# Will this change to a Trainium2 kernel pass its check?

The kernel runs 3 model parts in a row (pythia1b, helium, granmoe) on the 8 cores of one Trainium2 chip. It is written with Tile and Bass and kept as a source tree under src/, which a build step joins into one file. The check builds it, runs it in the instruction-level simulator with the race detector on, and compares the outputs with a reference. The source before the change passes.

## The change

~~~diff
--- a/src/granmoe/plan.py
+++ b/src/granmoe/plan.py
@@ -12,7 +12,7 @@
         self.angle_row = a("tail", 4992, "g_angle_row", [1, 64], BF, (0, 6))
         self.w_o = a("mlp", 36864, "g_w_o", [P, 1024], BF, (8, 10))
         self.keys = [a("hm", 3072 * j, f"g_keys{j}", [P, 24, 64], BF, (8, 9)) for j in range(3)]
-        self.v = [a("early", 32768 + 3072 * j, f"g_v{j}", [P, 24, 64], BF, (9, 10)) for j in range(3)]
+        self.v = [a("early", 20608 + 3072 * j, f"g_v{j}", [P, 24, 64], BF, (9, 10)) for j in range(3)]
         self.kt = a("early", 0, "g_kt", [P, PAIRS, KEYS], BF, (9, 10))
         self.y1 = a("small", 0, "g_y1", [P, K, ROWS], BF, (0, 11))
         self.sq = a("early", 14720, "g_sq", [P, K, ROWS], BF, (10, 10))
--- a/src/pythia1b/plan.py
+++ b/src/pythia1b/plan.py
@@ -48,7 +48,7 @@
         self.y = [a("late", 6144 + 3072 * j, f"y{j}", [P, 8, HALF], BF, (0, 10)) for j in range(2)]
         self.own = [[a("small", 6144 + 768 * (1 - h) + 384 * j, f"own{h}{j}", [P, HALF], BF, (5, 11)) for j in range(2)] for h in range(2)]
         self.seen = a("const", 1824, "seen", [1, 16], BF, (0, 1))
-        self.acc = [a("early", 24576, "acc0", [P, 4, HALF], F32, (10, 10)), a("early", 56320, "acc1", [P, 4, HALF], F32, (6, 6))]
+        self.acc = [a("early", 29824, "acc0", [P, 4, HALF], F32, (10, 10)), a("early", 56320, "acc1", [P, 4, HALF], F32, (6, 6))]
         self.rows = [[a("mlp", 16384 + 4096 * j, f"rows0{j}", [Q, 2, 8, P], BF, (10, 11)) for j in range(2)], a("small", 8448, "rows1", [Q, 2, 1, 256], BF, (6, 11))]
         self.late_rows = k.nc.dram_tensor("late_rows", [Q, 2, 8, 256], BF)
 
--- a/src/schedule.py
+++ b/src/schedule.py
@@ -51,7 +51,7 @@
 def attention_and_late_rows(k):
     p = k.py
     with Section(k) as s:
-        k.stream.run(s, helium_load.gate_up(k, 0))
+        k.stream.run(s, helium_load.gate_up(k, 0) + granmoe_load.projections(k) + helium_load.gate_up(k, 1))
         rest = scores.emit(k, s)
         up.tiles(k, s, LATE, (0,))
         project.turn_values(k, s)
@@ -84,7 +84,6 @@
         up.tiles(k, s, EARLY, (1, 2))
         fold.tile_on_dve(k, s, LATE, 1)
         up.tiles(k, s, EARLY, (3, 4))
-        k.stream.run(s, granmoe_load.projections(k))
     for j in range(2):
         k.x.gather_tiles(p.y[j][:], p.own[LATE][j][:])
 def helium(k):
@@ -92,8 +91,6 @@
     with Section(k) as s:
         last = [(f, *up.product(k, s, EARLY, f)) for f in (5, 6, 7)]
         up.finish(k, s, EARLY, *last[0])
-        wait(k.nc.sync, k.mark["hid", EARLY, 5])
-        k.stream.run(s, helium_load.gate_up(k, 1))
         gains = helium_norm.gains(k, s, 0)
         for one in last[1:]:
             up.finish(k, s, EARLY, *one)
@@ -106,15 +103,13 @@
         for f, made in enumerate(first):
             gate.finish(k, s, f, *made, root)
         gate.tiles(k, s, (3,), root)
+        k.stream.run(s, helium_load.down(k) + granmoe_load.output(k) + granmoe_load.cache(k, "k"))
     rows.send(k, p.late_rows, p.rows[LATE])
     with Section(k) as s:
         gate.tiles(k, s, (4, 5, 6), root)
         keys.pad(k, s)
-        k.stream.run(s, helium_load.down(k))
-        k.stream.run(s, granmoe_load.output(k))
-        k.stream.run(s, granmoe_load.cache(k, "k"))
+        k.stream.run(s, granmoe_load.cache(k, "v"))
     with Section(k) as s:
-        k.stream.run(s, granmoe_load.cache(k, "v"))
         helium_down.tiles(k, s, range(8))
     k.x.scatter_parts(k.he.recv[0][:], k.he.part[0][:])
     with Section(k) as s:
~~~

## Review

The change moves weight streams earlier in src/schedule.py and shifts the tiles g_v and acc0 in the early region. The first question is what the sections and order of src/schedule.py are before the change.

~~~text
$ cat -n src/schedule.py | sed -n '1,80p'
1	from src.common import rows, setup, warm
2	from src.common.exchange import Exchange
3	from src.common.kernel import Kernel
4	from src.common.names import ACT, ENG
5	from src.common.order import Section, wait
6	from src.granmoe import keys, load as granmoe_load, mix as granmoe_mix, norm as granmoe_norm, output, project as granmoe_project
7	from src.granmoe import rotation, scores as granmoe_scores
8	from src.granmoe.plan import Plan as GranmoePlan
9	from src.helium import down as helium_down, fold as helium_fold, gate, load as helium_load, norm as helium_norm
10	from src.helium.config import LAST
11	from src.helium.plan import Plan as HeliumPlan
12	from src.pythia1b import down, fold, load, mix, norm, project, scores, tables, up
13	from src.pythia1b.config import EARLY, LATE
14	from src.pythia1b.plan import Plan as PythiaPlan
15	EVEN, ODD = range(0, 16, 2), range(1, 16, 2)
16	def run(tc, ins, outs):
17	    k = Kernel(tc, ins, outs)
18	    setup.place(k)
19	    k.py, k.he, k.gr = PythiaPlan(k), HeliumPlan(k), GranmoePlan(k)
20	    targets = [*k.py.recv[LATE], *k.py.recv[EARLY], *k.py.y, k.gr.y1, *k.he.recv, k.gr.recv, k.he.rows, *k.py.rows[EARLY]]
21	    with tc.manual_schedule():
22	        setup.early(k)
23	        first_loads(k)
24	        k.x = Exchange(k, [t[:] for t in targets] + [k.py.late_rows[:, :, :, :]], 17)
25	        first_rows(k)
26	        attention_and_late_rows(k)
27	        late_exchange(k)
28	        helium(k)
29	        granmoe(k)
30	        ends(k)
31	        k.x.close()
32	    k.arena.close()
33	def first_loads(k):
34	    with Section(k) as s:
35	        load.rows(k, s)
36	        k.nc.scalar.preload_act_table(ACT.Sqrt)
37	        k.stream.batch(s, k.small[5], load.angles(k) + granmoe_load.angles(k), k.nc.scalar)
38	        k.stream.batch(s, k.small[0], k.vectors[0].loads(), k.nc.sync)
39	        k.stream.batch(s, k.small[1], k.vectors[1].loads(), k.nc.sync)
40	        wait(k.nc.gpsimd, k.mark["x", 2])
41	        s.frees(k.pool.up(k.nc.gpsimd.memset(k.py.seen[:], 0.0)), k.py.seen)
42	def first_rows(k):
43	    load.own_columns(k)
44	    with Section(k) as s:
45	        for name, marks in zip(("w_k", "w_q", "w_v"), (k.stream.run(s, w) for w in load.projections(k))):
46	            for i, mark in enumerate(marks):
47	                k.mark[name, i] = mark
48	        k.stream.run(s, load.weights(k))
49	        vectors, more = norm.emit(k, s)
50	        project.emit(k, s, vectors, more)
51	def attention_and_late_rows(k):
52	    p = k.py
53	    with Section(k) as s:
54	        k.stream.run(s, helium_load.gate_up(k, 0))
55	        rest = scores.emit(k, s)
56	        up.tiles(k, s, LATE, (0,))
57	        project.turn_values(k, s)
58	        for one in rest:
59	            scores.divide(k, s, *one)
60	        up.tiles(k, s, LATE, (1, 2))
61	        mix.turn(k, s, LATE)
62	        up.tiles(k, s, LATE, (3,))
63	        mix.values(k, s, LATE)
64	        up.tiles(k, s, LATE, (4,))
65	        mix.turn(k, s, EARLY)
66	        up.tiles(k, s, LATE, (5,))
67	        mix.values(k, s, EARLY)
68	        up.tiles(k, s, LATE, (6, 7))
69	        s.frees(k.mark["scores"], p.q, p.k)
70	    with Section(k) as s:
71	        tables.residual(k, s)
72	        rotation.spread(k, s)
73	    rotation.emit(k)
74	    for j, which in enumerate((EVEN, ODD)):
75	        with Section(k) as s:
76	            down.tiles(k, s, LATE, which)
77	        k.x.scatter_parts(p.recv[LATE][j][:], p.part[LATE][j][:])
78	def late_exchange(k):
79	    p = k.py
80	    with Section(k) as s:
~~~

Lines 51 to 69 show gate_up 0 streamed at the head of attention_and_late_rows, where the change adds projections and gate_up 1. What follows in late_exchange, helium and granmoe, and where is each later load placed?

~~~text
$ cat -n src/schedule.py | sed -n '78,157p'
78	def late_exchange(k):
79	    p = k.py
80	    with Section(k) as s:
81	        up.tiles(k, s, EARLY, (0,))
82	        wait(k.nc.vector, k.mark["hid", EARLY, 0])
83	        fold.tile_on_dve(k, s, LATE, 0)
84	        up.tiles(k, s, EARLY, (1, 2))
85	        fold.tile_on_dve(k, s, LATE, 1)
86	        up.tiles(k, s, EARLY, (3, 4))
87	        k.stream.run(s, granmoe_load.projections(k))
88	    for j in range(2):
89	        k.x.gather_tiles(p.y[j][:], p.own[LATE][j][:])
90	def helium(k):
91	    p = k.py
92	    with Section(k) as s:
93	        last = [(f, *up.product(k, s, EARLY, f)) for f in (5, 6, 7)]
94	        up.finish(k, s, EARLY, *last[0])
95	        wait(k.nc.sync, k.mark["hid", EARLY, 5])
96	        k.stream.run(s, helium_load.gate_up(k, 1))
97	        gains = helium_norm.gains(k, s, 0)
98	        for one in last[1:]:
99	            up.finish(k, s, EARLY, *one)
100	        k.nc.scalar.preload_act_table(ACT.Sqrt)
101	        gains += helium_norm.gains(k, s, 1)
102	        total = helium_norm.squares(k, s)
103	        first = [gate.first_products(k, s, gains), *(gate.products(k, s, f) for f in (1, 2))]
104	        rows.turn(k, s, p.own[LATE], (0, 1), p.rows[LATE], p.rows[LATE][:, :, 0])
105	        root = helium_norm.root(k, s, total)
106	        for f, made in enumerate(first):
107	            gate.finish(k, s, f, *made, root)
108	        gate.tiles(k, s, (3,), root)
109	    rows.send(k, p.late_rows, p.rows[LATE])
110	    with Section(k) as s:
111	        gate.tiles(k, s, (4, 5, 6), root)
112	        keys.pad(k, s)
113	        k.stream.run(s, helium_load.down(k))
114	        k.stream.run(s, granmoe_load.output(k))
115	        k.stream.run(s, granmoe_load.cache(k, "k"))
116	    with Section(k) as s:
117	        k.stream.run(s, granmoe_load.cache(k, "v"))
118	        helium_down.tiles(k, s, range(8))
119	    k.x.scatter_parts(k.he.recv[0][:], k.he.part[0][:])
120	    with Section(k) as s:
121	        helium_down.tiles(k, s, range(8, 16))
122	        output.zeros(k, s)
123	def granmoe(k):
124	    p, he = k.py, k.he
125	    with Section(k) as s:
126	        down.tiles(k, s, EARLY, EVEN[:2])
127	        helium_fold.tile(k, s, 0)
128	    k.x.send(k.gr.y1[:], he.own[0][:, LAST], repeat="R p t -> S p R t")
129	    k.x.scatter_parts(he.recv[1][:], he.part[1][:])
130	    with Section(k) as s:
131	        k.nc.scalar.preload_act_table(ACT.Sqrt)
132	        down.tiles(k, s, EARLY, EVEN[2:6])
133	        h, squared = granmoe_norm.rows(k, s)
134	        root = granmoe_norm.root(k, s, squared)
135	        there = granmoe_project.emit(k, s, h, root)
136	        down.tiles(k, s, EARLY, EVEN[6:])
137	    k.x.scatter_parts(p.recv[EARLY][0][:], p.part[EARLY][0][:])
138	    with Section(k) as s:
139	        new, _ = granmoe_project.turn(k, s, there)
140	        down.tiles(k, s, EARLY, ODD[:2])
141	        folded = helium_fold.tile_on_dve(k, s, 1)
142	        down.tiles(k, s, EARLY, ODD[2:4])
143	        rows.turn(k, s, he.own, (0, 1), he.rows, he.rows[:, :, :, 0], folded)
144	        helium_fold.arrived(k, s)
145	    rows.send_tiles(k, he.rows)
146	    with Section(k) as s:
147	        down.tiles(k, s, EARLY, ODD[4:])
148	        folded = fold.tile_on_dve(k, s, EARLY, 0)
149	    k.x.scatter_parts(p.recv[EARLY][1][:], p.part[EARLY][1][:])
150	    with Section(k) as s:
151	        turned = keys.pairs(k, s, range(12))
152	        wait(k.nc.sync, turned[5])
153	        rows.turn(k, s, p.own[EARLY], (0,), p.rows[EARLY][0], p.rows[EARLY][0][:, :, 0], folded)
154	        there = granmoe_scores.emit(k, s, turned)
155	        there = granmoe_mix.turn(k, s, there)
156	    rows.send(k, p.rows[EARLY][0], p.rows[EARLY][0])
157	    out = k.outs[0]
~~~

Lines 87, 95, 96 and 113 to 117 show where the six moved streams stood, with a wait on hid EARLY 5 ahead of gate_up 1. Which regions, offsets and phase ranges do the tiles of src/pythia1b/plan.py have?

~~~text
$ cat -n src/pythia1b/plan.py | sed -n '1,70p'
1	from src.common.names import BF, F32, P
2	from src.pythia1b.config import FF_TILES, HALF, K, Q, ROWS
3	class Plan:
4	    def __init__(self, k):
5	        a = k.arena.place
6	        self.w_k = a("early", 0, "w_k", [P, K, 256], BF, (0, 2))
7	        self.w_q = a("early", 8192, "w_q", [P, K, 256], BF, (0, 2))
8	        self.w_v = a("early", 16384, "w_v", [P, K, 256], BF, (0, 2))
9	        self.x = [a("early", 24576 + 4096 * i, f"x{i}", [P, 2048], BF, (0, 1)) for i in range(3)]
10	        self.xt = a("early", 36864, "xt", [P, K, ROWS], BF, (1, 2))
11	        self.ha = a("early", 49152, "ha", [P, K, ROWS + 2], BF, (1, 2))
12	        self.hm = a("hm", 0, "hm", [P, K, ROWS + 2], BF, (1, 6))
13	        self.w_o = a("mlp", 0, "w_o", [P, 2, 2048], BF, (0, 10))
14	        self.w_up = [a("mlp", 8192 * (1 + i), f"w_up{i}", [P, 4, 1024], BF, (0, 6)) for i in range(4)]
15	        self.w_down = [a("mlp", 8192 * (5 + i), f"w_down{i}", [P, 2, 2048], BF, (0, 10)) for i in range(4)]
16	        self.stats = a("att", 14208, "stats", [P, 2, 4, 6], F32, (1, 2))
17	        self.sums = a("att", 14400, "sums", [P, 2], F32, (1, 2))
18	        self.junk = a("att", 5376, "junk", [P, 2048], BF, (1, 1))
19	        self.mv = a("att", 14496, "mv", [P, 2, 3], F32, (1, 2))
20	        self.var = a("att", 14528, "var", [P, 2, 2], F32, (1, 2))
21	        self.split = a("att", 14560, "split", [P, 2, 2, 3], BF, (1, 2))
22	        self.mean = a("part", 6144, "mean_bc", [P, ROWS], F32, (2, 8))
23	        self.root = a("part", 7680, "root_bc", [P, ROWS], F32, (2, 8))
24	        self.tmp = [a("part", 9216 + 1536 * i, f"tmp{i}", [P, ROWS], F32, (2, 2)) for i in range(2)]
25	        self.pre = [a("part", 9216 + 768 * i, f"pre{i}", [P, HALF], F32, (3, 8)) for i in range(4)]
26	        self.folded = a("const", 1632, "folded", [P, 14, 2], F32, (2, 6))
27	        self.up_bias = a("const", 1760, "up_bias", [P, FF_TILES, 2], F32, (2, 6))
28	        self.soft = a("const", 1536, "soft", [Q, 4, 4], F32, (3, 4))
29	        self.bias = a("const", 1600, "bias_od", [P, 2], F32, (0, 11))
30	        self.xc = a("att", 2304, "xc", [P, 3, 256], BF, (1, 6))
31	        self.angle_rows = a("att", 1536, "angle_rows", [Q, 2, P], BF, (0, 1))
32	        self.angles = a("part", 2048, "angles", [Q, 4, 4, 32], BF, (0, 2))
33	        self.xct = a("att", 0, "xct", [P, 2, ROWS], BF, (0, 11))
34	        self.cos = a("att", 3840, "cos", [64, ROWS], BF, (0, 2))
35	        self.sin = a("att", 4608, "sin", [64, ROWS], BF, (0, 2))
36	        self.k = a("att", 5376, "k", [P, 2, ROWS], BF, (2, 4))
37	        self.q = a("att", 6912, "q", [P, 2, ROWS], BF, (2, 4))
38	        self.v = a("att", 8448, "v", [P, 3, 256], BF, (2, 4))
39	        self.vt = a("part", 0, "vt", [P, 2, ROWS], BF, (2, 4))
40	        self.turn = a("att", 9984, "turn", [64, 2, ROWS], F32, (2, 2))
41	        self.p = [a("att", 9984 + 768 * i, f"p{i}", [Q, ROWS], BF, (3, 4)) for i in range(4)]
42	        self.pt = [a("att", 3840, "pt_early", [P, 2, HALF], BF, (4, 4)), a("att", 13056, "pt_late", [P, 3, HALF], BF, (4, 4))]
43	        self.mix = [a("att", 1536, "mix_early", [P, 2, HALF], BF, (4, 10)), a("att", 4608, "mix_late", [P, 2, HALF], BF, (4, 5))]
44	        self.hid = [[a("hid", 3072 * (1 - h) + 384 * f, f"hid{h}{f}", [P, HALF], BF, (4, 5) if h else (6, 10)) for f in range(FF_TILES)] for h in range(2)]
45	        self.part = [[a("part", 3072 * j, f"part{h}{j}", [P, 8, HALF], BF, (5, 6) if h else (10, 11)) for j in range(2)] for h in range(2)]
46	        self.recv = [None, [a("late", 3072 * j, f"recv1{j}", [P, 8, HALF], BF, (0, 6)) for j in range(2)]]
47	        self.recv[0] = [a(*at, f"recv0{j}", [P, 8, HALF], BF, life) for j, (at, life) in enumerate(((("att", 2304), (7, 11)), (("mlp", 24576), (10, 11))))]
48	        self.y = [a("late", 6144 + 3072 * j, f"y{j}", [P, 8, HALF], BF, (0, 10)) for j in range(2)]
49	        self.own = [[a("small", 6144 + 768 * (1 - h) + 384 * j, f"own{h}{j}", [P, HALF], BF, (5, 11)) for j in range(2)] for h in range(2)]
50	        self.seen = a("const", 1824, "seen", [1, 16], BF, (0, 1))
51	        self.acc = [a("early", 24576, "acc0", [P, 4, HALF], F32, (10, 10)), a("early", 56320, "acc1", [P, 4, HALF], F32, (6, 6))]
52	        self.rows = [[a("mlp", 16384 + 4096 * j, f"rows0{j}", [Q, 2, 8, P], BF, (10, 11)) for j in range(2)], a("small", 8448, "rows1", [Q, 2, 1, 256], BF, (6, 11))]
53	        self.late_rows = k.nc.dram_tensor("late_rows", [Q, 2, 8, 256], BF)
~~~

Pythia w_up lives at mlp 8192 on and hm to phase 6. Which regions, offsets and phase ranges do the tiles of src/granmoe/plan.py have, among them g_v at the old place 32768?

~~~text
$ cat -n src/granmoe/plan.py | sed -n '1,50p'
1	from src.common.names import BF, F32, P
2	from src.granmoe.config import K, KEYS, PAIRS, ROWS
3	class Plan:
4	    def __init__(self, k):
5	        a = k.arena.place
6	        self.w_q = a("tail", 0, "g_w_q", [P, K, P], BF, (0, 10))
7	        self.w_kv = a("tail", 2048, "g_w_kv", [P, K, P], BF, (0, 10))
8	        self.rot = a("tail", 4096, "g_rot", [P, 3, P], BF, (0, 10))
9	        self.sel = a("small", 384, "g_sel", [P, 2, P], BF, (0, 6))
10	        self.swp = a("small", 896, "g_swp", [P, 2, P], BF, (0, 6))
11	        self.angles = a("tail", 4864, "g_angles", [P, 64], BF, (5, 6))
12	        self.angle_row = a("tail", 4992, "g_angle_row", [1, 64], BF, (0, 6))
13	        self.w_o = a("mlp", 36864, "g_w_o", [P, 1024], BF, (8, 10))
14	        self.keys = [a("hm", 3072 * j, f"g_keys{j}", [P, 24, 64], BF, (8, 9)) for j in range(3)]
15	        self.v = [a("early", 32768 + 3072 * j, f"g_v{j}", [P, 24, 64], BF, (9, 10)) for j in range(3)]
16	        self.kt = a("early", 0, "g_kt", [P, PAIRS, KEYS], BF, (9, 10))
17	        self.y1 = a("small", 0, "g_y1", [P, K, ROWS], BF, (0, 11))
18	        self.sq = a("early", 14720, "g_sq", [P, K, ROWS], BF, (10, 10))
19	        self.h = a("early", 15104, "g_h", [P, K, ROWS], BF, (10, 10))
20	        self.root = a("early", 15488, "g_root", [P, ROWS], F32, (10, 10))
21	        self.qkv = a("early", 15584, "g_qkv", [P, 2, ROWS], BF, (10, 10))
22	        self.qb = a("early", 15680, "g_qb", [P, PAIRS * 52], BF, (10, 10))
23	        self.vn = a("early", 16928, "g_vn", [ROWS, 64], BF, (10, 10))
24	        self.p = a("early", 17056, "g_p", [48, KEYS], BF, (10, 10))
25	        self.pt = a("early", 17728, "g_pt", [P, 3, 48], BF, (10, 10))
26	        self.mix = a("early", 18016, "g_mix", [P, ROWS], BF, (10, 10))
27	        self.y2 = a("early", 18112, "g_y2", [P, K, ROWS], BF, (11, 11))
28	        self.rows = a("early", 18496, "g_rows", [ROWS, 1024], BF, (11, 11))
29	        self.soft = a("early", 20544, "g_soft", [48, 4], F32, (10, 10))
30	        self.recv = a("small", 3072, "g_recv", [P, 8, 192], BF, (0, 11))
~~~

Which lines of src/helium/plan.py place tiles, and in which regions and phase ranges, so that overlaps can be worked out?

~~~text
$ grep -rnE . src/helium/plan.py
1:from src.common.names import BF, F32, P
2:from src.helium.config import FF, K, PARTS, ROWS
3:class Plan:
4:    def __init__(self, k):
5:        a = k.arena.place
6:        self.w_gate = [a("early", at, f"w_gate{i}", [P, K, PARTS[i][1]], BF, (3, 8)) for i, at in enumerate((0, 32768))]
7:        self.w_up = [a("early", at, f"h_w_up{i}", [P, K, PARTS[i][1]], BF, (3, 8)) for i, at in enumerate((16384, 44544))]
8:        self.w_down = [a("mlp", 8192 * (1 + i), f"h_w_down{i}", [P, 2, 2048], BF, (8, 9)) for i in range(3)]
9:        self.w_down.append(a("mlp", 32768, "h_w_down3", [P, 1, 2048], BF, (8, 9)))
10:        self.g = [a("early", 56320 + 768 * i, f"g{i}", [P, ROWS], F32, (8, 8)) for i in range(2)]
11:        self.u = [a("early", 57856 + 768 * i, f"u{i}", [P, ROWS], F32, (8, 8)) for i in range(2)]
12:        self.root = a("early", 59392, "root", [P, ROWS], F32, (8, 8))
13:        self.sq = [a("att", 11520 + 1536 * i, f"sq{i}", [P, 4, ROWS], BF, (8, 8)) for i in range(2)]
14:        self.acc = [a("part", 0 + 1536 * i, f"h_acc{i}", [P, 2, ROWS], F32, (8, 8)) for i in range(2)]
15:        self.sums = a("small", 11008, "h_sums", [P, ROWS], BF, (8, 8))
16:        self.seen = a("small", 9472, "h_seen", [1, 16], BF, (10, 10))
17:        self.h = [a("att", 5376 + 3072 * j, f"h{j}", [P, 8, ROWS], BF, (8, 8)) for j in range(2)]
18:        self.hid = [a("hid", 384 * f, f"h_hid{f}", [P, ROWS], BF, (8, 9)) for f in range(len(FF))]
19:        self.part = [a("part", 6144 + 3072 * j, f"h_part{j}", [P, 8, ROWS], BF, (9, 10)) for j in range(2)]
20:        self.recv = [a("late", 3072 * j, f"h_recv{j}", [P, 8, ROWS], BF, (9, 11)) for j in range(2)]
21:        self.own = [a("small", 7680 + 384 * j, f"h_own{j}", [P, ROWS], BF, (10, 11)) for j in range(2)]
22:        self.rows = a("mlp", 8192, "h_rows", [96, 2, 2, 8, P], BF, (10, 11))
~~~

The helium plan puts h_w_up0 at early 16384 and w_gate1 at early 32768, both live to 8; the new g_v at 20608 and acc0 at 29824 start between these two offsets. Which lines define the arena and the streams that place and guard them?

~~~text
$ grep -rnE 'class |def ' src/common
src/common/evacuate.py:3:def copy(k, engine, bank, ready, out, in_):
src/common/evacuate.py:10:def add_column(k, engine, bank, ready, out, in_, column):
src/common/evacuate.py:17:def add_tensor(k, bank, ready, out, in_, other, column=None):
src/common/evacuate.py:26:def add_then_scale(k, bank, ready, out, in_, column, factor):
src/common/transpose.py:2:def into(k, bank, pairs, rows, *marks):
src/common/warm.py:3:def fill(k, s, n):
src/common/arena.py:15:class Arena:
src/common/arena.py:16:    def __init__(self, nc):
src/common/arena.py:26:    def close(self):
src/common/arena.py:28:    def place(self, region, at, name, shape, dtype, phases):
src/common/banks.py:2:class Bank:
src/common/banks.py:3:    def __init__(self, nc, i):
src/common/banks.py:8:class Banks:
src/common/banks.py:9:    def __init__(self, nc):
src/common/banks.py:12:    def next(self, section):
src/common/stream.py:3:class Stream:
src/common/stream.py:4:    def __init__(self, k):
src/common/stream.py:9:    def load(self, s, tensor, dst, src, queue=None):
src/common/stream.py:17:    def batch(self, s, count, loads, queue):
src/common/stream.py:22:    def run(self, s, loads):
src/common/order.py:1:class Count:
src/common/order.py:2:    def __init__(self, tc, name):
src/common/order.py:7:    def up(self, inst, after=None, by=1):
src/common/order.py:13:def flat(marks):
src/common/order.py:19:def wait(engine, *marks):
src/common/order.py:25:class Section:
src/common/order.py:26:    def __init__(self, k):
src/common/order.py:28:    def __enter__(self):
src/common/order.py:37:    def frees(self, mark, *tensors):
src/common/order.py:43:    def __exit__(self, *exc):
src/common/constants.py:2:def identity(nc, t):
src/common/constants.py:6:def causal_mask(nc, t, rows):
src/common/constants.py:9:def swap_matrix(nc, t, half):
src/common/setup.py:5:def place(k):
src/common/setup.py:13:def early(k):
src/common/setup.py:22:def eps_column(k, eps):
src/common/setup.py:25:def column(k, name, i):
src/common/setup.py:29:def columns(k, name, n):
src/common/rows.py:4:def turn(k, s, own, which, rows, out, *marks):
src/common/rows.py:13:def send(k, dst, src):
(67 lines in all)
~~~

The definitions stand in src/common/arena.py, stream.py and order.py. What does src/common/stream.py count and wait for in load, batch and run, and on which queue does it issue?

~~~text
$ cat -n src/common/stream.py | sed -n '1,45p'
1	from src.common.order import Count, wait
2	LANES = 8
3	class Stream:
4	    def __init__(self, k):
5	        self.nc = k.nc
6	        self.lanes = [Count(k.tc, f"lane{i}") for i in range(LANES)]
7	        self.last = [None] * LANES
8	        self.turn = 0
9	    def load(self, s, tensor, dst, src, queue=None):
10	        i = self.turn % LANES
11	        self.turn += 1
12	        queue = queue or self.nc.sync
13	        wait(queue, self.last[i])
14	        self.last[i] = self.lanes[i].up(queue.dma_start(out=dst, in_=src), by=16)
15	        s.frees(self.last[i], tensor)
16	        return self.last[i]
17	    def batch(self, s, count, loads, queue):
18	        for _, dst, src in loads:
19	            mark = count.up(queue.dma_start(out=dst, in_=src), by=16)
20	        s.frees(mark, *(tensor for tensor, _, _ in loads))
21	        return mark
22	    def run(self, s, loads):
23	        return [self.load(s, tensor, dst, src) for tensor, dst, src in loads]
~~~

Stream.load waits for its lane's last DMA. What does a Section in src/common/order.py wait for on entry and on exit, and what does frees release?

~~~text
$ cat -n src/common/order.py | sed -n '1,70p'
1	class Count:
2	    def __init__(self, tc, name):
3	        self.name, self.sem = name, tc.alloc_semaphore(name)
4	        self.n = 0
5	        self.entry = 0
6	        self.seen = {}
7	    def up(self, inst, after=None, by=1):
8	        if after is not None and after[1] > after[0].entry:
9	            inst.wait_op(after[0].sem, after[1] - after[0].entry, "sem-ge")
10	        inst.then_inc(self.sem, by)
11	        self.n += by
12	        return self, self.n
13	def flat(marks):
14	    for mark in marks:
15	        if isinstance(mark, list):
16	            yield from flat(mark)
17	        elif mark is not None:
18	            yield mark
19	def wait(engine, *marks):
20	    for mark in flat(marks):
21	        count, value = mark
22	        if value > count.entry and value > count.seen.get(engine, 0):
23	            engine.wait_ge(count.sem, value - count.entry)
24	            count.seen[engine] = value
25	class Section:
26	    def __init__(self, k):
27	        self.k, self.done, self.last, self.constants = k, {}, {}, {}
28	    def __enter__(self):
29	        for count in self.k.counts:
30	            count.entry = count.n
31	            count.seen = {}
32	        self.guard = self.k.tc.tile_critical(done=self.done)
33	        self.guard.__enter__()
34	        self.banks = {}
35	        self.k.section = self
36	        return self
37	    def frees(self, mark, *tensors):
38	        count, value = mark
39	        assert value > count.entry, "a mark from before this section"
40	        for t in tensors:
41	            before = self.last.get((t.name, count.name))
42	            self.last[t.name, count.name] = (count, max(value, before[1] if before else 0), t)
43	    def __exit__(self, *exc):
44	        if exc[0] is None:
45	            for bank in self.banks.values():
46	                for mark in flat([bank.free]):
47	                    if mark[1] > mark[0].entry:
48	                        self.frees(mark, bank.tensor)
49	            for count, value, t in self.last.values():
50	                self.done.setdefault((count.sem, value - count.entry), []).append(t[:])
51	            for count in self.k.counts:
52	                if count.n > count.entry:
53	                    self.done.setdefault((count.sem, count.n - count.entry), [])
54	            if self.done:
55	                self.done[next(iter(self.done))].extend(t[:] for t in self.constants.values())
56	            self.k.section = None
57	        return self.guard.__exit__(*exc)
~~~

Section adds no wait between two instructions inside itself. What does up.product read for EARLY tiles 5 to 7?

~~~text
$ cat -n src/pythia1b/up.py | sed -n '1,60p'
1	from src.common import matmul
2	from src.common.names import ACT, ALU, P
3	from src.common.order import wait
4	from src.pythia1b import norm
5	from src.pythia1b.config import HALF, K, LATE, columns
6	def product(k, s, half, f):
7	    p = k.py
8	    bank = k.banks.next(s)
9	    first = columns(half).start
10	    n = HALF + 2 if half == LATE else HALF
11	    pairs = [(p.w_up[c // 4][:, c % 4, f * P:(f + 1) * P], p.hm[:, c, first:first + n]) for c in range(K)]
12	    done = matmul.group(k, bank, bank.f[:, 0:n], pairs)
13	    s.frees(done, p.hm, *p.w_up)
14	    return bank, done
15	def finish(k, s, half, f, bank, done):
16	    nc, p = k.nc, k.py
17	    pre, kept, m = p.pre[f % 4], p.folded[:, 6 + f, :], None
18	    if half == LATE:
19	        wait(nc.vector, done)
20	        m = k.dve.up(nc.vector.tensor_tensor(out=kept, in0=bank.f[:, HALF:HALF + 2], in1=p.up_bias[:, f, :], op=ALU.add))
21	        s.frees(m, p.up_bias)
22	    m = norm.centre(k, bank, done, HALF, columns(half), pre, kept[:, 0:1], m, k.mark.get(("pre", f % 4)))
23	    wait(nc.scalar, m)
24	    there = k.act.up(nc.scalar.activation(out=p.hid[half][f][:], in_=pre[:], func=ACT.Gelu_apprx_tanh, bias=kept[:, 1:2], scale=1.0))
25	    k.mark["hid", half, f] = k.mark["pre", f % 4] = there
26	    s.frees(there, p.hid[half][f], pre, p.folded)
27	    s.frees(m, p.mean, p.root, p.folded)
28	def tiles(k, s, half, which):
29	    for f in which:
30	        finish(k, s, half, f, *product(k, s, half, f))
~~~

up.product reads p.w_up and p.hm on the PE. Which marks and engines do gate.products, gate.finish and gate.tiles of src/helium/gate.py use, and do they put any wait on the sync queue?

~~~text
$ cat -n src/helium/gate.py | sed -n '1,75p'
1	from src.common.names import ACT, ALU, P
2	from src.common.order import wait
3	from src.helium.config import FF, K, ROWS
4	ORDER = [2 * r + j for j in range(2) for r in range(8)]
5	def step(k, w, f, out, i):
6	    nc, p, n, c = k.nc, k.he, FF[f], ORDER[i]
7	    weights = w[f // 4][:, c, f % 4 * P:f % 4 * P + n]
8	    return nc.tensor.matmul(out, lhsT=weights, rhs=p.h[c % 2][:, c // 2, :], start=i == 0, stop=i == K - 1)
9	def products(k, s, f):
10	    nc, p, n = k.nc, k.he, FF[f]
11	    bank = k.banks.next(s)
12	    wait(nc.tensor, bank.free)
13	    outs = [bank.f[0:n, 0:ROWS], bank.f[0:n, ROWS:2 * ROWS]]
14	    for w, out in zip((p.w_gate, p.w_up), outs):
15	        for i in range(K):
16	            inst = step(k, w, f, out, i)
17	    done = k.pe.up(inst)
18	    s.frees(done, p.w_gate[f // 4], p.w_up[f // 4], *p.h)
19	    return (bank, bank), outs, done
20	def first_products(k, s, gains):
21	    nc, p = k.nc, k.he
22	    banks = [k.banks.next(s) for _ in range(2)]
23	    wait(nc.tensor, *(bank.free for bank in banks))
24	    outs = [bank.f[:, 0:ROWS] for bank in banks]
25	    for i in range(K):
26	        wait(nc.tensor, gains[i])
27	        for w, out in zip((p.w_gate, p.w_up), outs):
28	            inst = step(k, w, 0, out, i)
29	    return banks, outs, k.pe.up(inst)
30	def finish(k, s, f, banks, outs, done, root):
31	    nc, p, n = k.nc, k.he, FF[f]
32	    g, u = p.g[f % 2], p.u[f % 2]
33	    wait(nc.vector, done, root, k.mark.get(("g", f % 2)))
34	    banks[0].free = k.dve.up(nc.vector.tensor_tensor(out=g[0:n], in0=outs[0], in1=p.root[0:n], op=ALU.mult))
35	    wait(nc.scalar, banks[0].free)
36	    b = k.act.up(nc.scalar.activation(out=g[0:n], in_=g[0:n], func=ACT.Silu))
37	    banks[1].free = k.dve.up(nc.vector.tensor_tensor(out=u[0:n], in0=outs[1], in1=p.root[0:n], op=ALU.mult))
38	    wait(nc.vector, b, banks[1].free)
39	    there = k.dve.up(nc.vector.tensor_tensor(out=p.hid[f][0:n], in0=g[0:n], in1=u[0:n], op=ALU.mult))
40	    k.mark["g", f % 2] = there
41	    s.frees(there, p.hid[f], g, u, p.root)
42	    s.frees(b, g)
43	def tiles(k, s, which, root):
44	    for f in which:
45	        finish(k, s, f, *products(k, s, f), root)
~~~

gate.py puts no wait on sync. Which tiles do projections, output and cache of src/granmoe/load.py fill?

~~~text
$ cat -n src/granmoe/load.py | sed -n '1,60p'
1	from src.common.names import P
2	from src.granmoe.config import TILES
3	def tiles(ap):
4	    return ap.rearrange("(k p) n -> p k n", p=P)
5	def angles(k):
6	    t = k.gr.angle_row
7	    return [(t, t[:, 32 * i:32 * i + 32], k.ins[name][0:1, :]) for i, name in enumerate(("granmoe_cos", "granmoe_sin"))]
8	def projections(k):
9	    p = k.gr
10	    return [(p.w_q, p.w_q[:], tiles(k.ins["granmoe_w_q"][:, :])),
11	            (p.w_kv, p.w_kv[:, :, 0:64], tiles(k.ins["granmoe_w_k"][:, :])),
12	            (p.w_kv, p.w_kv[:, :, 64:128], tiles(k.ins["granmoe_w_v"][:, :]))]
13	def cache(k, which):
14	    tensors = k.gr.keys if which == "k" else k.gr.v
15	    src = k.ins[f"granmoe_{which}_past"]
16	    return [(tensors[j], tensors[j][0:n], src[:, 0, P * j:P * j + n, :].rearrange("b p e -> p b e")) for j, n in TILES]
17	def output(k):
18	    return [(k.gr.w_o, k.gr.w_o[:], k.ins["granmoe_w_o"][:, :])]
~~~

down and cache k overwrite w_up and hm bytes. Which lines of src wait on nc.sync or issue on it, so that an order of the sync queue behind up.product 5 to 7 could be found?

~~~text
$ grep -rnE 'nc\.sync|\bsync\b' src
src/schedule.py:38:        k.stream.batch(s, k.small[0], k.vectors[0].loads(), k.nc.sync)
src/schedule.py:39:        k.stream.batch(s, k.small[1], k.vectors[1].loads(), k.nc.sync)
src/schedule.py:95:        wait(k.nc.sync, k.mark["hid", EARLY, 5])
src/schedule.py:152:        wait(k.nc.sync, turned[5])
src/schedule.py:158:    rows.store(k, [ENG.SP], [(k.nc.sync, p.rows[LATE][:, :, 0], out[192:384, 0:256]),
src/schedule.py:159:                            (k.nc.sync, p.late_rows[:, :, 1:8].rearrange("p t r f -> p t (r f)"), out[192:384, 256:])])
src/schedule.py:174:    rows.store(k, [ENG.SP], [(k.nc.sync, k.he.rows[:].rearrange("p t j r f -> p t (j r f)"), k.outs[1][:, :]),
src/schedule.py:175:                            *rows.halves([k.nc.sync] * 2, p.rows[EARLY], k.outs[0][0:192, :])])
src/common/stream.py:12:        queue = queue or self.nc.sync
src/granmoe/project.py:28:    wait(nc.sync, vbank.free)
~~~

The nc.sync grep showed no line of helium's first section naming sync besides line 95. The open part was the reads of w_up and hm beside the moved streams. Does the check find the race of the sync DMAs with up.product 5 to 7?

## Verdict

1. The change streams down, output and cache k in helium's first section, gate_up 1 and projections in attention, cache v with gate tiles 4 to 6, and moves g_v and acc0.
2. Closed: g_v ends at 20608 + 9216 = 29824, where acc0 begins and ends at 32896. h_w_up0 serves tiles 0 to 3 (gate.py 7), in the section before cache v.
3. Fires: schedule.py 93 issues up.product EARLY 5 to 7 in helium's first section. up.py 11 reads all w_up (mlp 8192 to 40960) and hm. The same section now streams h_w_down (mlp 8192 on), g_w_o (36864) and g_keys (hm 0 on). Before, the streams stood in the next section, behind the done value of w_up and hm (up.py 13).
4. Section adds no wait between two instructions inside itself. The deleted line 95 was a wait on sync in the section; Stream.load waits for its lane, and gate.py gives sync nothing.
5. Unordered DMA writes against PE reads: data race.

Forecast: data race.

## The check

~~~text
tile_stack_pythia1b_helium_granmoe.py: 49 modules, 1496 lines
E   concourse.bass_interp.WorkerRaceCondition: Worker process crashed during simulation: 1 (exit code 1), 2 (exit code 1), 3 (exit code 1), 4 (exit code 1), 5 (exit code 1), 6 (exit code 1), 7 (exit code 1), 8 (exit code 1)
E   Worker 1 raised bass_rust.RaceCondition: Single-core race (core 0)
E   WRITE(timed_kernel/h_w_down0_198) without proper synchronization with prior op READ(timed_kernel/w_up0_113) which is PE instruction #623, but this WRITE is only synchronized with PE instructions through #622. The current op is SDMA packets on HWDGE queue of SP (qSPDynamicHW) engines 0,1,2,3,4,5,6,7,8,9,10,11,12,13,14,15 (#44 on engine 0).
E   Prior Instruction I-1566 :  PE Matmult wait:S[act]>=47 out=[dt.float32@bank1_set:[[512, 128], [1, 192]]] in=[dt.bfloat16@timed_kernel/hm_111_set:[[6176, 128], [1, 192]], dt.bfloat16@timed_kernel/w_up0_113_set+640:[[4096, 128], [1, 128]]] start_tensor_calc=True stop_tensor_calc=False tile_size=(128, 128) tile_position=(0, 0)  layer=timed_kernel
E   Current Instruction I-1854 :  SP DMACopy wait:S[pe]>=64 out=[dt.bfloat16@timed_kernel/h_w_down0_198_set:[[4096, 128], [2048, 2], [1, 2048]]] in=[dt.bfloat16@helium_w_down_set:[[2048, 128], [262144, 2], [1, 2048]]] queue=qSPDynamicHW mode=Copy oob_is_err=True cce_op=AluOpType.bypass single_packet=False ant_dge_precooked=True  update:S[lane0]+=16 layer=timed_kernel
E   Prior READ AP: PhysicalAccessPattern(ap=[[4096, 128], [1, 128]], offset=640, dtype=dt.bfloat16, dynamic_ap_info=None, memref='timed_kernel/w_up0_113', memsetref='timed_kernel/w_up0_113_set', shape_register=None, bass_ap=None)
E   Current WRITE AP: PhysicalAccessPattern(ap=[[4096, 128], [2048, 2], [1, 2048]], offset=0, dtype=dt.bfloat16, dynamic_ap_info=None, memref='timed_kernel/h_w_down0_198', memsetref='timed_kernel/h_w_down0_198_set', shape_register=None, bass_ap=None)
E   Shadow view of prior READ:721
E   Shadow view of current WRITE:1031
E   Prior Instruction Traceback:
E     File "test_sim_stack_pythia1b_helium_granmoe.py", line 1161, in test_tile_stack_pythia1b_helium_granmoe
E       _rtest()
E     File "test_sim_stack_pythia1b_helium_granmoe.py", line 867, in test_tile_stack_pythia1b_helium_granmoe
E       _ret = tile_stack_pythia1b_helium_granmoe_kernel(tc, ins, outs)
E     File "src/main.py:15, in tile_stack_pythia1b_helium_granmoe_kernel
E       schedule__run(tc, ins, outs)
E     File "src/schedule.py:28, in schedule__run
E       schedule__helium(k)
E     File "src/schedule.py:92, in schedule__helium
E       last = [(f, *pythia1b_up__product(k, s, pythia1b_config__EARLY, f)) for f in (5, 6, 7)]
E     File "src/pythia1b/up.py:12, in pythia1b_up__product
E       done = common_matmul__group(k, bank, bank.f[:, 0:n], pairs)
E     File "src/common/matmul.py:7, in common_matmul__group
E       inst = nc.tensor.matmul(out, lhsT=left, rhs=right, start=i == 0, stop=i == last)
E   Current Instruction Traceback:
E     File "test_sim_stack_pythia1b_helium_granmoe.py", line 1161, in test_tile_stack_pythia1b_helium_granmoe
E       _rtest()
E     File "test_sim_stack_pythia1b_helium_granmoe.py", line 867, in test_tile_stack_pythia1b_helium_granmoe
E       _ret = tile_stack_pythia1b_helium_granmoe_kernel(tc, ins, outs)
E     File "src/main.py:15, in tile_stack_pythia1b_helium_granmoe_kernel
E       schedule__run(tc, ins, outs)
E     File "src/schedule.py:28, in schedule__run
E       schedule__helium(k)
E     File "src/schedule.py:106, in schedule__helium
E       k.stream.run(s, helium_load__down(k) + granmoe_load__output(k) + granmoe_load__cache(k, "k"))
E     File "src/common/stream.py:23, in run
E       return [self.load(s, tensor, dst, src) for tensor, dst, src in loads]
E     File "src/common/stream.py:14, in load
E       self.last[i] = self.lanes[i].up(queue.dma_start(out=dst, in_=src), by=16)
E   caused by RuntimeError: in instruction I-1854: OpDebugInfo(OpDebugInfoData { op_name: None, tensorizer_id: None, filename: Some("tile_stack_pythia1b_helium_granmoe.py"), lineno: Some(181), bass_funcname: Some("common_stream__Stream.load"), kernel_name: Some("test_tile_stack_pythia1b_helium_granmoe:timed_kernel"), 
E   (The other workers' errors are in this exception's `raised`, and on stderr.)
1 failed
~~~

## Finding the cause

The run answered the question: the detector reports the h_w_down0 DMA of schedule.py line 106 writing over w_up0, read by the PE matmul of line 92. up.py line 14 returns the done mark as the last item of each product. Does a sync wait on the mark of tile 7 order the streams behind these reads?

RaceCondition on core 0: the SP DMACopy writing h_w_down0, issued at schedule.py line 106, is not ordered behind the PE matmul that reads w_up0, issued at line 92 through up.py line 12; its column offset 640 = 5 * 128 makes it tile 5. The DMA is ordered with PE instructions through #622, while the read is #623. Both accesses now lie in one Section body; the DMA's pe >= 64 likely stands for the preceding sections' PE work. The change moved down, output and cache k from the next section to line 106. The same reads also face g_w_o over w_up3 and g_keys over hm, through tile 7.

~~~diff
--- a/src/schedule.py
+++ b/src/schedule.py
@@ -103,6 +103,7 @@
         for f, made in enumerate(first):
             gate.finish(k, s, f, *made, root)
         gate.tiles(k, s, (3,), root)
+        wait(k.nc.sync, last[-1][2])
         k.stream.run(s, helium_load.down(k) + granmoe_load.output(k) + granmoe_load.cache(k, "k"))
     rows.send(k, p.late_rows, p.rows[LATE])
     with Section(k) as s:
~~~

The kernel likely passes: sync waits for the PE mark of up.product tile 7, which follows tiles 5 and 6 on the PE, so the h_w_down, g_w_o and g_keys DMAs start after the last reads of w_up and hm. The earlier streams keep their new places.

~~~text
tile_stack_pythia1b_helium_granmoe.py: 49 modules, 1497 lines
Relative error of output 0 in the simulator: 3.685e-03
Relative error of output 1 in the simulator: 4.546e-03
Relative error of output 2 in the simulator: 4.608e-03
1 passed
~~~

## Why

In helium's first section, src/schedule.py issues up.product for EARLY tiles 5 to 7, whose PE matmuls read w_up and hm. The change streamed h_w_down, g_w_o and g_keys on the sync queue in that same Section, and src/helium/plan.py places h_w_down0 at mlp 8192, where w_up0 lies. The first run raised RaceCondition: the h_w_down0 write was synchronized with PE instructions through #622, while #623 read w_up0. With a sync wait on tile 7's PE mark ahead of the streams, the check passed. One wait precedes all three streams, so g_w_o over w_up3 and g_keys over hm are not isolated. Here, streaming h_w_down over w_up failed in the Section of the last w_up reads without a wait on their PE mark, and held behind that wait or, before the change, in the following Section.

Read before the verdict: src/schedule.py:1-80, src/schedule.py:78-157, src/pythia1b/plan.py:1-70, src/granmoe/plan.py:1-50, src/common/stream.py:1-45, src/common/order.py:1-70, src/pythia1b/up.py:1-60, src/helium/gate.py:1-75, src/granmoe/load.py:1-60.
